# Will this change to a Trainium2 kernel pass its check?

The kernel runs 3 model parts in a row (wan, longf, mobilellm) on the 8 cores of one Trainium2 chip. It is written with Tile and Bass and kept as a source tree under src/, which a build step joins into one file. The check builds it, runs it in the instruction-level simulator with the race detector on, and compares the outputs with a reference. The source before the change passes.

## The change

~~~diff
--- a/src/common/consts.py
+++ b/src/common/consts.py
@@ -5,7 +5,7 @@
 def bufs(stages):
     last = stages[-1]
     return [
-        Buf("tables", (128, 2, 128), F32, stages[0], stages[1]),
+        Buf("tables", (128, 2, 128), F32, stages[0], "w_att"),
         Buf("ident", (128, 128), BF16, stages[0], last),
         Buf("turn", (128, 128), BF16, stages[0], last),
         Buf("half", (128, 128), BF16, stages[0], last),
--- a/src/longf/layer.py
+++ b/src/longf/layer.py
@@ -13,7 +13,8 @@
     x = a["l_x"]
     half = lambda v, t: v[:, :, TILE * t:TILE * t + TILE]
     z = [sublayer.start_sum(ctx, half(x, t), "b_o") for t in range(2)]
-    play((qkv.project(ctx), None), (beside, None))
+    project = qkv.project(ctx)
+    play((project, 1), (beside, 1), (project, 1), (beside, 1), (project, None), (beside, None))
     net.land(ctx.halo_k, nc.tensor)
     mix, x1, hid = ([a.next(n) for _ in range(2)] for n in ("l_mix", "l_x1", "l_hid"))
     look = attention.attend(ctx, mix)
--- a/src/mobilellm/sublayer.py
+++ b/src/mobilellm/sublayer.py
@@ -82,5 +82,5 @@
         cols = slice(WIDTH * c, WIDTH * c + WIDTH)
         nc.vector.tensor_add(y[:, cols], x1[:, cols], got[:, 0, :])
         done(c)
-    yield from share_and_add(ctx, "m_down", "m_part", "m_in_d", 3, product, finish, add)
+    yield from share_and_add(ctx, "m_down", "m_part", "m_in_d", 3, product, finish, add, lag=1)
 
--- a/src/schedule.py
+++ b/src/schedule.py
@@ -26,14 +26,14 @@
     arena = Arena(sbuf, [*ring_bufs(stages, "w_cross"), *consts.bufs(stages), *wan_plan.bufs(), *longf_plan.bufs(stages[0]), *mobilellm_plan.bufs(stages[0])], stages)
     ctx = Ctx(nc, tc, ins, outs, arena, Banks(psum))
     ctx.net, ctx.rank, ctx.tables = Net(tc), nc.partition_id(), Tables(nc)
-    ctx.stream = Stream(tc, arena, wan_plan.loads(ins) + longf_plan.loads(ins) + mobilellm_plan.loads(ins), "w_up.4")
+    ctx.stream = Stream(tc, arena, wan_plan.loads(ins, ctx.rank) + longf_plan.loads(ins) + mobilellm_plan.loads(ins), "w_up.4")
     holds = [nc.dram_tensor(f"y{i}_hold", shape, BF16) for i, shape in enumerate(([1024, 1536], [640, 768]))]
     with tc.manual_schedule():
         ctx.consts = consts.Consts(ctx)
         handed = []
-        wan.run(ctx, lambda c: (longf_qkv.halo_buffers(c), mobilellm.clear_first(c)), lambda: (longf_start.fetches(ctx), mobilellm_start.fetches(ctx)),
+        rest = wan.run(ctx, lambda c: (longf_qkv.halo_buffers(c), mobilellm.clear_first(c)), lambda: (longf_start.fetches(ctx), mobilellm_start.fetches(ctx)),
                 chain(longf.prepare(ctx), mobilellm.prepare(ctx)), lambda: handed.append(longf_handover.send(ctx)))
-        longf.run(ctx, handed[0], wan_output.rows(ctx), lambda: handed.append(mobilellm_handover.send_columns(ctx)))
+        longf.run(ctx, handed[0], chain(rest, wan_output.rows(ctx)), lambda: handed.append(mobilellm_handover.send_columns(ctx)))
         longf_output.rows(ctx)
         rows = mobilellm_handover.send_rows(ctx)
         h = mobilellm_handover.columns(ctx, handed[1])
--- a/src/wan/layer.py
+++ b/src/wan/layer.py
@@ -7,33 +7,34 @@
     clear_first(ctx)
     start.inputs(ctx)
     ctx.stream.ahead(3)
-    start.source_vectors(ctx)
     start.vectors(ctx)
     ctx.stream.ahead(4)
     start.memory_rows(ctx)
-    ctx.stream.ahead(3)
+    start.source_vectors(ctx)
+    ctx.stream.ahead(1)
     start.more_vectors(ctx)
     fetch_more()
     ctx.consts.cast()
     mod.activate(ctx)
+    mod.condition(ctx)
+    part, res = mod.own_part(ctx, ["w_mod_a"]), [a.next("x0h") for _ in range(2)]
     for t in range(2):
         ln1.stats(ctx, t)
-    mod.condition(ctx)
-    part = mod.own_part(ctx)
-    for t in range(2):
-        ln1.normalize(ctx, t)
-        next(part)
-    res = [a.next("x0h") for _ in range(2)]
-    ln1.residual(ctx, 0, res[0])
+    ln1.normalize(ctx, 0)
     drain(part)
-    sent = mod.post(ctx)
+    ln1.normalize(ctx, 1)
     start.products(ctx)
-    start.source_products(ctx)
-    start.rotary(ctx)
-    ln1.residual(ctx, 1, res[1])
-    mod.land(ctx, sent)
+    drain(mod.land(ctx, 0, ctx.nc.tensor))
     ln1.modulate(ctx)
     return res
+def after_keys(ctx, res):
+    start.rotary(ctx)
+    yield
+    for t in range(2):
+        ln1.residual(ctx, t, res[t])
+        yield
+    start.source_products(ctx)
+    yield
 def keys(ctx):
     a, nc, vec = ctx.arena, ctx.nc, ctx.vecs["early"]
     sq, sums = a.next("sq"), []
@@ -72,17 +73,20 @@
     yield from source.project(ctx)
     ctx.source_sent = source.send(ctx)
 def before_out(ctx):
-    mod.biases(ctx)
-    yield
+    yield from mod.own_part(ctx, ["w_mod_b.0", "w_mod_b.1"])
     yield from source.finish(ctx, ctx.source_sent)
     ctx.net.retire("source", ctx.nc.vector)
+    yield from mod.land(ctx, 24, ctx.nc.tensor)
+    mod.biases(ctx)
     yield
 def run(ctx, clear_first, fetch_more, prepare, half_done):
     a, net, nc = ctx.arena, ctx.net, ctx.nc
     ctx.k_in, ctx.v_in, ctx.sums = [a.next("k_in") for _ in range(3)], [a.next("v_in") for _ in range(3)], {}
     res = begin(ctx, clear_first, fetch_more)
-    k, v = keys(ctx), values(ctx)
-    play((k, HEADS + 2), (v, 2), (k, None), (v, None), (queries(ctx), None), (source_positions(ctx), None))
+    k, v, small = keys(ctx), values(ctx), after_keys(ctx, res)
+    play((k, 1), (small, 1), (k, HEADS + 1), (small, 1), (v, 2), (k, None), (v, None), (small, 1), (queries(ctx), None), (small, None))
+    ctx.stream.hold(net, ctx.arrivals[-1])
+    drain(source_positions(ctx))
     ctx.vecs["wan"].turn(TURN)
     proj.query_scale(ctx, "q", ctx.q_sums, a["qstat"], a["qstat_in"], a["rq"])
     pieces = before_out(ctx)
@@ -97,15 +101,16 @@
     play((look, 3))
     for t in ctx.arrivals[3:]:
         net.land(t, nc.tensor)
-    play((look, 4), (pieces, 1), (look, 3), (out[0], 1), (look, 1), (out[0], 1), (look, 1), (out[0], 1), (look, 1), (out[0], 1), (look, 1),
-         (out[0], 1), (look, 1), (out[0], 1), (pieces, 1), (look, None), (out[0], 1), (pieces, 1), (query[0], 1))
+    play((look, 2), (pieces, 1), (look, 1), (pieces, 2), (look, 1), (pieces, 1), (look, 1), (pieces, 1), (look, 1), (pieces, 2), (look, 1), (pieces, 2),
+         (look, 1), (pieces, None), (out[0], 1), (look, 1), (out[0], 1), (look, 1), (out[0], 1), (look, 1), (out[0], 1), (look, 1),
+         (out[0], 1), (look, 1), (out[0], 1), (look, None), (out[0], 1), (query[0], 1))
     for name in ("k_near", "k_far", "k_hop", "v_near", "v_far", "v_hop"):
         net.retire(name, nc.tensor)
     mix2, xb2 = [a.next("mixT") for _ in range(2)], [a.next("x2") for _ in range(2)]
     seek = [cross.attend(ctx, t, cq[t], stat[t], stat_in[t], rc[t], mix2[t]) for t in range(2)]
     out2 = [reduce.attention_out(ctx, t, "w_co", mix2[t], xb2[t], "in_co", res=xb[t], bias_row=2) for t in range(2)]
     norm = [ffn.norm(ctx, t, xb2[t]) for t in range(2)]
-    play((query[0], 1), (pieces, None), (out[1], 1), (query[0], 2), (out[1], 1), (query[0], 1), (out[1], 1), (seek[0], 1), (out[1], 1), (seek[0], 3),
+    play((query[0], 1), (out[1], 1), (query[0], 2), (out[1], 1), (query[0], 1), (out[1], 1), (seek[0], 1), (out[1], 1), (seek[0], 3),
          (out[1], 1), (seek[0], 1), (out[1], 1), (seek[0], 1), (out[1], 1), (query[1], 1), (seek[0], 1), (query[1], 2), (seek[0], None),
          (out2[0], 1), (query[1], 1), (out2[0], 1), (query[1], 1), (out2[0], 1), (seek[1], 1), (out2[0], 1),
          (seek[1], 3), (out2[0], 1), (seek[1], 1), (out2[0], 1), (seek[1], 1), (out2[0], 1), (norm[0], 1), (seek[1], 1), (norm[0], 1),
@@ -115,5 +120,7 @@
     play((up[0], 3), (out2[1], 1), (up[0], 1), (out2[1], 1), (up[0], 1), (out2[1], 1), (norm[1], 1), (up[0], 1), (norm[1], 1),
          (ffn.halve(ctx, 0, xb2[0]), None), (up[0], 1), (norm[1], 1), (up[0], 1), (norm[1], None), (up[0], None), (ffn.halve(ctx, 1, xb2[1]), None), (prepare, 1),
          (up[1], 3), (prepare, 1), (up[1], 3), (prepare, None), (up[1], None))
-    drain(ffn.down(ctx, half_done))
+    down = ffn.down(ctx, half_done)
+    play((down, 6))
+    return down
 
--- a/src/wan/mod.py
+++ b/src/wan/mod.py
@@ -14,37 +14,40 @@
     rows = ctx.arena["cond_rows"]
     ctx.tables.use(SILU)
     ctx.nc.scalar.activation(rows[:], rows[:], ACT.Silu)
-def own_part(ctx):
-    nc, a = ctx.nc, ctx.arena
-    cond, ps = a["condT"], ctx.banks.take((0,), (128, 9), F32)
-    for c in range(3):
-        w = ctx.stream.get(f"w_mod.{c}", shape=(12, 384))
+def own_part(ctx, slots):
+    nc, a, n = ctx.nc, ctx.arena, 3 * len(slots)
+    cond, ps, own, rows = a["condT"], ctx.banks.take((0,), (128, n), F32), a.next("mod_own"), a.next("mod_rows")
+    for c, slot in enumerate(slots):
+        w = ctx.stream.get(slot, shape=(12, 384))
         for j in range(3):
             accumulate(nc, ps[:, 3 * c + j:3 * c + j + 1],
                        [(w[:, k, 128 * j:128 * j + 128], cond[:, k:k + 1]) for k in range(KT)])
-        yield
-    nc.vector.tensor_add(a["mod_own"][:], ps[:], ctx.vecs["b_mod"].col("b_mod", 0, 9))
-    ps = ctx.banks.take((1,), (9, 128), F32)
-    nc.tensor.transpose(ps[:], a["mod_own"][:], ctx.consts.exact[:])
-    nc.vector.tensor_copy(a["mod_rows"][:], ps[:])
     yield
-def post(ctx):
-    dst, src = ctx.arena["mods_rows"], ctx.arena["mod_rows"]
-    return ctx.net.post("mod", lambda r: [Send(q, dst[9 * r:9 * r + 9, :], src[:], 8) for q in range(RANKS)], [dst], [src])
-def land(ctx, t):
-    nc, a = ctx.nc, ctx.arena
-    ctx.net.land(t, nc.tensor)
-    ps = ctx.banks.take((1,), (128, 72), F32)
-    nc.tensor.transpose(ps[:], a["mods_rows"][:], ctx.consts.exact[:72, :72])
-    nc.vector.tensor_copy(a["mods"][:], ps[:])
-    for i in range(2):
-        nc.vector.tensor_scalar(a["mod_plus"][:, i, :], mod(ctx, 3 * i + 1, 0, KT), 1.0, None, op0=ALU.add)
+    nc.vector.tensor_copy(own[:, 0:n], ps[:])
+    yield
+    ps = ctx.banks.take((0,), (n, 128), F32)
+    nc.tensor.transpose(ps[:], own[:, 0:n], ctx.consts.exact[:])
+    yield
+    nc.vector.tensor_copy(rows[0:n], ps[:])
+    dst = a.next("mods_rows")
+    ctx.mod_sent = n, dst, ctx.net.post(f"mod{n}", lambda r: [Send(q, dst[n * r:n * r + n, :], rows[0:n], 8) for q in range(RANKS)], [dst], [rows])
+    yield
+def land(ctx, at, engine):
+    nc, a, (n, rows, t) = ctx.nc, ctx.arena, ctx.mod_sent
+    ctx.net.land(t, engine)
+    ps = ctx.banks.take((0,), (128, RANKS * n), F32)
+    nc.tensor.transpose(ps[:], rows[0:RANKS * n], ctx.consts.exact[:RANKS * n, :RANKS * n])
+    yield
+    nc.vector.tensor_add(a["mods"][:, at:at + RANKS * n], ps[:], ctx.vecs["b_mod"].col("b_mod", at, RANKS * n))
+    i = 0 if at == 0 else 1
+    nc.vector.tensor_scalar(a["mod_plus"][:, i, :], mod(ctx, 3 * i + 1, 0, KT), 1.0, None, op0=ALU.add)
+    ctx.net.retire(f"mod{n}", nc.vector)
+    yield
 def biases(ctx):
     nc, a, vec = ctx.nc, ctx.arena, ctx.vecs["wan"]
     for i, (k, b) in enumerate(((2, "b_o"), (5, "b_down"))):
         nc.vector.scalar_tensor_tensor(a["mod_bias"][:, i, :], mod(ctx, k, 0, KT), 0.5, vec.col(b, 0, KT), op0=ALU.mult, op1=ALU.mult)
     nc.vector.tensor_scalar(a["mod_bias"][:, 2, :], vec.col("b_co", 0, KT), 0.5, None, op0=ALU.mult)
-    ctx.net.retire("mod", nc.vector)
 def mod(ctx, i, k=0, n=1):
     a = 12 * i + k
     return ctx.arena["mods"][:, a:a + n]
--- a/src/wan/plan.py
+++ b/src/wan/plan.py
@@ -1,3 +1,4 @@
+from concourse import bass
 from src.common.arena import Buf
 from src.common.stream import Load, tall
 from src.common.types import BF16, F32
@@ -6,16 +7,16 @@
 def bufs():
     s = "w_start"
     return [
-        Buf("cond_rows", (12, 128), BF16, s, s), Buf("condT", (128, 12), BF16, s, s),
-        Buf("b_vrows", (16, 128), BF16, s, s), Buf("b_vcols", (128, 16), F32, s, s),
+        Buf("cond_rows", (12, 128), BF16, s, s), Buf("condT", (128, 12), BF16, s, "w_att"),
+        Buf("b_vrows", (72, 128), BF16, s, s), Buf("b_vcols", (128, 72), F32, s, "w_att"),
         Buf("e_vrows", (24, 128), BF16, s, "w_mod"), Buf("e_vcols", (128, 24), F32, s, "w_q"),
         Buf("w_vrows", (96, 128), BF16, s, "w_mem"), Buf("w_vcols", (128, 96), F32, s, "w_down"),
-        Buf("s_vrows", (8, 128), BF16, s, "w_mod"), Buf("s_vcols", (128, 8), F32, s, "w_mem"),
+        Buf("s_vrows", (8, 128), BF16, s, "w_mem"), Buf("s_vcols", (128, 8), F32, s, "w_mem"),
         Buf("bg", (128, 12), F32, s, "w_q"), Buf("gg", (128, 2), F32, s, "w_mem"), Buf("bg_source", (128, 2), F32, s, "w_mem"),
-        Buf("mod_own", (128, 9), F32, s, "w_mod"), Buf("mod_rows", (9, 128), F32, s, "w_att"),
-        Buf("mods_rows", (72, 128), F32, s, "w_mod"), Buf("mods", (128, 72), F32, s, "w_down"),
+        Buf("mod_own", (128, 6), F32, s, "w_att", copies=2), Buf("mod_rows", (6, 128), F32, s, "w_att", copies=2),
+        Buf("mods_rows", (48, 128), F32, s, "w_att", copies=2), Buf("mods", (128, 72), F32, s, "w_down"),
         Buf("mod_plus", (128, 2, KT), F32, s, "w_up"), Buf("mod_bias", (128, 3, KT), F32, s, "w_down"),
-        Buf("x_rows", (128, 2, 1536), BF16, s, "w_mod"), Buf("n_rows", (128, 2, 1536), BF16, s, "w_mod"),
+        Buf("x_rows", (128, 2, 1536), BF16, s, "w_q"), Buf("n_rows", (128, 2, 1536), BF16, s, "w_mod"),
         Buf("bn", (128, 2, 3, 6), F32, s, s), Buf("mv", (128, 2, 2), F32, s, s),
         Buf("nT", (128, 2, KT, 128), BF16, s, "w_mod"),
         Buf("mem_rows", (128, 2, 1536), BF16, s, "w_mem"), Buf("memT", (128, KT, MEM), BF16, "w_q", "w_mem"),
@@ -23,7 +24,7 @@
         Buf("ck_sq", (128, 2, MEM), BF16, "w_mem", "w_mem"), Buf("ck_sum", (1, MEM), F32, "w_mem", "w_att"), Buf("ck_sums", (8, MEM), F32, s, "w_att"),
         Buf("x0h", (128, KT, 128), BF16, s, "w_cross", copies=2), Buf("x2h", (128, 2, KT, 128), BF16, "w_up", "w_down"),
         Buf("hT", (128, 2, KT, 128), BF16, "w_mod", "w_q"),
-        Buf("cs_rows", (128, 2, 2, 64), BF16, s, "w_mod"), Buf("cs_twice", (128, 2, 2, 128), BF16, s, "w_mod"),
+        Buf("cs_rows", (128, 2, 2, 64), BF16, s, "w_kv"), Buf("cs_twice", (128, 2, 2, 128), BF16, s, "w_kv"),
         Buf("cosT", (128, T), F32, s, "w_q"), Buf("sinT", (128, T), F32, s, "w_q"),
         Buf("xg", (128, 2, T), BF16, "w_kv", "w_q", copies=3), Buf("sq", (128, 6, T), BF16, "w_kv", "w_q"),
         Buf("t1", (128, 2, T), F32, "w_kv", "w_q", copies=2), Buf("t3", (128, 2, T), F32, "w_kv", "w_kv", copies=3),
@@ -53,17 +54,18 @@
         Buf("x3T", (128, KT, T), BF16, "w_down", "l_qkv"), Buf("x3b", (128, 8, 6, 32), BF16, "w_down", "l_att"),
         Buf("y_rows", (128, 2, 1536), BF16, "w_out", "m_out"),
     ]
-def loads(ins):
-    out = []
+def loads(ins, rank):
+    out = [Load("w_mod_a", ((0, 128, (12, 384)), None, tall(ins["wan_w_mod"], bass.ds(rank * 384, 384))))]
     def tall12(w, c, n=384):
         out.append(Load(f"{w}.{c}", ((0, 128, (12, n)), None, tall(ins["wan_" + w], slice(384 * c, 384 * c + n)))))
-    for c in range(3):
-        tall12("w_mod", c)
     for w in ("w_k", "w_v", "w_q"):
         for c in range(2):
             tall12(w, c)
     out.append(Load("w_ckv", ((0, 128, (12, 192)), None, tall(ins["wan_w_ck"], slice(0, 192))),
                     ((12 * 192, 128, (12, 192)), None, tall(ins["wan_w_cv"], slice(0, 192)))))
+    for c in range(2):
+        at = bass.ds(rank * 768 + 3072 + 384 * c, 384)
+        out.append(Load(f"w_mod_b.{c}", ((0, 128, (12, 384)), None, tall(ins["wan_w_mod"], at))))
     for w in ("w_o", "w_cq", "w_co"):
         for c in range(2):
             if w == "w_cq":
--- a/src/wan/specs.py
+++ b/src/wan/specs.py
@@ -1,7 +1,6 @@
 SIDE, GROUP, ALL = "hbm", ("core_a", "core_b"), ("core_a", "core_b", "hbm")
 def specs():
-    out = {"wan_x": (GROUP, None), "wan_cos": (GROUP, None), "wan_sin": (GROUP, None),
-           "wan_w_mod": (None, ALL), "wan_b_mod": (ALL,)}
+    out = {"wan_x": (GROUP, None), "wan_cos": (GROUP, None), "wan_sin": (GROUP, None)}
     for n in ("q", "k", "v", "cq"):
         out[f"wan_w_{n}"], out[f"wan_b_{n}"] = (None, SIDE), (SIDE,)
     out["wan_w_ck"] = out["wan_w_cv"] = (None, ALL)
~~~

## Review

The diff extends tile lifetimes in src/wan/plan.py (condT, x_rows, cs_rows, s_vrows) and moves w_mod loads. This read of plan.py asks which stages each Wan tile is given and how large each is, so that extended lifetimes can be compared with neighbours.

~~~text
$ cat -n src/wan/plan.py | sed -n '1,80p'
1	from src.common.arena import Buf
2	from src.common.stream import Load, tall
3	from src.common.types import BF16, F32
4	from src.wan.config import FF_OWN, KT, MEM, T, UP_TILES
5	STAGES = ["w_start", "w_mod", "w_kv", "w_q", "w_mem", "w_att", "w_cross", "w_ln2", "w_up", "w_down", "w_out"]
6	def bufs():
7	    s = "w_start"
8	    return [
9	        Buf("cond_rows", (12, 128), BF16, s, s), Buf("condT", (128, 12), BF16, s, s),
10	        Buf("b_vrows", (16, 128), BF16, s, s), Buf("b_vcols", (128, 16), F32, s, s),
11	        Buf("e_vrows", (24, 128), BF16, s, "w_mod"), Buf("e_vcols", (128, 24), F32, s, "w_q"),
12	        Buf("w_vrows", (96, 128), BF16, s, "w_mem"), Buf("w_vcols", (128, 96), F32, s, "w_down"),
13	        Buf("s_vrows", (8, 128), BF16, s, "w_mod"), Buf("s_vcols", (128, 8), F32, s, "w_mem"),
14	        Buf("bg", (128, 12), F32, s, "w_q"), Buf("gg", (128, 2), F32, s, "w_mem"), Buf("bg_source", (128, 2), F32, s, "w_mem"),
15	        Buf("mod_own", (128, 9), F32, s, "w_mod"), Buf("mod_rows", (9, 128), F32, s, "w_att"),
16	        Buf("mods_rows", (72, 128), F32, s, "w_mod"), Buf("mods", (128, 72), F32, s, "w_down"),
17	        Buf("mod_plus", (128, 2, KT), F32, s, "w_up"), Buf("mod_bias", (128, 3, KT), F32, s, "w_down"),
18	        Buf("x_rows", (128, 2, 1536), BF16, s, "w_mod"), Buf("n_rows", (128, 2, 1536), BF16, s, "w_mod"),
19	        Buf("bn", (128, 2, 3, 6), F32, s, s), Buf("mv", (128, 2, 2), F32, s, s),
20	        Buf("nT", (128, 2, KT, 128), BF16, s, "w_mod"),
21	        Buf("mem_rows", (128, 2, 1536), BF16, s, "w_mem"), Buf("memT", (128, KT, MEM), BF16, "w_q", "w_mem"),
22	        Buf("ck_part", (128, 2, MEM), BF16, "w_mem", "w_att"), Buf("cv_part", (128, 2, 192), BF16, "w_mem", "w_att"),
23	        Buf("ck_sq", (128, 2, MEM), BF16, "w_mem", "w_mem"), Buf("ck_sum", (1, MEM), F32, "w_mem", "w_att"), Buf("ck_sums", (8, MEM), F32, s, "w_att"),
24	        Buf("x0h", (128, KT, 128), BF16, s, "w_cross", copies=2), Buf("x2h", (128, 2, KT, 128), BF16, "w_up", "w_down"),
25	        Buf("hT", (128, 2, KT, 128), BF16, "w_mod", "w_q"),
26	        Buf("cs_rows", (128, 2, 2, 64), BF16, s, "w_mod"), Buf("cs_twice", (128, 2, 2, 128), BF16, s, "w_mod"),
27	        Buf("cosT", (128, T), F32, s, "w_q"), Buf("sinT", (128, T), F32, s, "w_q"),
28	        Buf("xg", (128, 2, T), BF16, "w_kv", "w_q", copies=3), Buf("sq", (128, 6, T), BF16, "w_kv", "w_q"),
29	        Buf("t1", (128, 2, T), F32, "w_kv", "w_q", copies=2), Buf("t3", (128, 2, T), F32, "w_kv", "w_kv", copies=3),
30	        Buf("kstat", (128, T), F32, "w_kv", "w_q"), Buf("kstat_in", (128, T), F32, s, "w_kv"),
31	        Buf("rk", (128, T), F32, "w_kv", "w_att", copies=2),
32	        Buf("qstat", (128, 2), F32, s, "w_down"), Buf("qstat_in", (128, 2), F32, s, "w_down"), Buf("rq", (128, 2), F32, s, "w_down"),
33	        Buf("ck", (128, 6, MEM), BF16, s, "w_ln2"), Buf("cv", (128, 2, 768), BF16, s, "w_ln2"),
34	        Buf("k_own", (128, 6, T), BF16, "w_kv", "w_att"), Buf("k_in", (128, 6, T), BF16, s, "w_att", copies=3),
35	        Buf("v_own", (128, 2, 768), BF16, "w_kv", "w_att"), Buf("v_in", (128, 2, 768), BF16, s, "w_att", copies=3),
36	        Buf("qT", (128, 6, T), BF16, "w_q", "w_att"),
37	        Buf("p", (128, 1024), BF16, "w_att", "w_ln2", copies=3),
38	        Buf("pT", (128, 8, 128), BF16, "w_att", "w_ln2", copies=2),
39	        Buf("st", (128, 8), F32, s, "w_down", copies=6),
40	        Buf("mixT", (128, 6, 128), BF16, "w_att", "w_up", copies=2),
41	        Buf("x1", (128, KT, 128), BF16, "w_att", "w_ln2", copies=2), Buf("x2", (128, KT, 128), BF16, "w_cross", "w_up", copies=2),
42	        Buf("part", (128, 4, 128), BF16, "w_att", "w_down", copies=6),
43	        Buf("in_o", (128, 4, 128), BF16, "w_q", "w_cross", copies=6),
44	        Buf("in_co", (128, 4, 128), BF16, "w_att", "w_up", copies=6),
45	        Buf("in_down", (128, 4, 128), BF16, "w_ln2", "w_down", copies=6),
46	        Buf("cqT", (128, 6, 128), BF16, "w_att", "w_ln2", copies=2), Buf("csq", (128, 6, 128), BF16, "w_att", "w_cross", copies=1),
47	        Buf("cstat", (128, 1), F32, s, "w_down", copies=2), Buf("cstat_in", (128, 1), F32, s, "w_down", copies=2),
48	        Buf("rc", (128, 1), F32, s, "w_down", copies=2),
49	        Buf("mean", (128, 128), F32, "w_ln2", "w_up", copies=2), Buf("rstd", (128, 128), F32, "w_ln2", "w_up", copies=2),
50	        Buf("sq2", (128, KT, 128), BF16, "w_ln2", "w_up"),
51	        Buf("h2T", (128, 2, KT, 128), BF16, "w_ln2", "w_up"),
52	        Buf("hid", (128, UP_TILES, T), BF16, "w_up", "w_down"),
53	        Buf("x3T", (128, KT, T), BF16, "w_down", "l_qkv"), Buf("x3b", (128, 8, 6, 32), BF16, "w_down", "l_att"),
54	        Buf("y_rows", (128, 2, 1536), BF16, "w_out", "m_out"),
55	    ]
56	def loads(ins):
57	    out = []
58	    def tall12(w, c, n=384):
59	        out.append(Load(f"{w}.{c}", ((0, 128, (12, n)), None, tall(ins["wan_" + w], slice(384 * c, 384 * c + n)))))
60	    for c in range(3):
61	        tall12("w_mod", c)
62	    for w in ("w_k", "w_v", "w_q"):
63	        for c in range(2):
64	            tall12(w, c)
65	    out.append(Load("w_ckv", ((0, 128, (12, 192)), None, tall(ins["wan_w_ck"], slice(0, 192))),
66	                    ((12 * 192, 128, (12, 192)), None, tall(ins["wan_w_cv"], slice(0, 192)))))
67	    for w in ("w_o", "w_cq", "w_co"):
68	        for c in range(2):
69	            if w == "w_cq":
70	                tall12(w, c)
71	            else:
72	                out.append(Load(f"{w}.{c}", ((0, 128, (6, 768)), None, tall(ins["wan_" + w], slice(768 * c, 768 * c + 768)))))
73	    for c in range(6):
74	        tall12("w_up", c, min(384, FF_OWN - 384 * c))
75	    down = ins["wan_w_down"]
76	    for c in range(6):
77	        cols = slice(256 * c, 256 * c + 256)
78	        out.append(Load(f"w_down.{c}", ((0, 128, (17, 256)), None, tall(down[0:17 * 128, :], cols)),
79	                        ((17 * 256, 64, (256,)), None, down[17 * 128:FF_OWN, cols])))
80	    return out
~~~

plan.py gives n_rows and nT the stages w_start to w_mod, mv w_start, xg, sq, t1 and t3 from w_kv, and mod_rows already to w_att. The diff's after_keys now issues residual, rotary and source_products late. This read asks which tiles ln1 reads and writes in stats, normalize, residual and modulate, and with which engine.

~~~text
$ cat -n src/wan/ln1.py | sed -n '1,60p'
1	from src.common.norms import row_stats
2	from src.common.transpose import rows_to_cols
3	from src.common.types import ACT, ALU
4	from src.wan.config import EPS, KT
5	from src.wan.mod import mod
6	RING = (4, 5, 6, 7)
7	def stats(ctx, t):
8	    row_stats(ctx, ctx.arena["mv"][:, t, :], ctx.arena["bn"][:, t], ctx.arena["x_rows"][:, t, :], EPS)
9	def normalize(ctx, t):
10	    nc, a = ctx.nc, ctx.arena
11	    x, n, mv, nT = a["x_rows"], a["n_rows"], a["mv"], a["nT"]
12	    nc.vector.tensor_scalar(n[:, t, :], x[:, t, :], mv[:, t, 0:1], mv[:, t, 1:2], op0=ALU.subtract, op1=ALU.mult)
13	    rows_to_cols(ctx, RING, n[:, t], KT, lambda k0, m, ps: nc.vector.tensor_copy(nT[:, t, k0:k0 + m, :], ps[:, :, :]), 6)
14	def residual(ctx, t, half_res):
15	    nc = ctx.nc
16	    rows_to_cols(ctx, RING, ctx.arena["x_rows"][:, t], KT, lambda k0, m, ps: nc.scalar.mul(half_res[:, k0:k0 + m, :], ps[:, :, :], 0.5), 6)
17	def modulate(ctx):
18	    nc, a = ctx.nc, ctx.arena
19	    nT, h, plus = a["nT"], a["hT"], a["mod_plus"]
20	    for k in range(KT):
21	        if k % 3 == 2:
22	            nc.scalar.activation(h[:, :, k, :], nT[:, :, k, :], ACT.Identity, bias=mod(ctx, 0, k), scale=plus[:, 0, k:k + 1])
23	        else:
24	            nc.vector.tensor_scalar(h[:, :, k, :], nT[:, :, k, :], plus[:, 0, k:k + 1], mod(ctx, 0, k), op0=ALU.mult, op1=ALU.add)
~~~

The printed stages in plan.py and the diff's longer last stages need a rule for placement. src/wan/plan.py imports Buf from src/common/arena.py, so this read asks how the arena turns first and last stages into offsets.

~~~text
$ cat -n src/common/arena.py | sed -n '1,75p'
1	from dataclasses import dataclass
2	from concourse import bass, mybir
3	BANK = 2048
4	LIMIT = 212_800
5	@dataclass(frozen=True)
6	class Buf:
7	    name: str
8	    shape: tuple
9	    dtype: object
10	    first: str
11	    last: str
12	    copies: int = 1
13	    @property
14	    def slot_bytes(self):
15	        n = 1
16	        for d in self.shape[1:]:
17	            n *= d
18	        return -(-n * mybir.dt.size(self.dtype) // 32) * 32
19	    @property
20	    def bytes(self):
21	        return self.slot_bytes * self.copies
22	def place(bufs, stages):
23	    at = {s: i for i, s in enumerate(stages)}
24	    span = {b.name: (at[b.first], at[b.last]) for b in bufs}
25	    long = lambda b: 1 + span[b.name][1] - span[b.name][0]
26	    for key in (lambda b: -b.bytes * long(b), lambda b: -b.bytes * long(b) ** 2, lambda b: -b.bytes * long(b) ** 0.5,
27	                lambda b: (-long(b), -b.bytes), lambda b: -b.bytes, lambda b: (span[b.name][0], -b.bytes)):
28	        placed, lost = _lowest(sorted(bufs, key=key), span)
29	        if not lost:
30	            return placed
31	    raise AssertionError(f"SBUF plan: no room for {lost}")
32	def _lowest(bufs, span):
33	    placed = {}
34	    for b in bufs:
35	        lo, hi = span[b.name]
36	        assert lo <= hi, b.name
37	        taken = sorted((placed[o.name], placed[o.name] + o.bytes) for o in bufs
38	                       if o.name in placed and span[o.name][0] <= hi and lo <= span[o.name][1])
39	        off = 0
40	        for a, z in taken:
41	            if off + b.bytes <= a:
42	                break
43	            off = max(off, z)
44	        if off + b.bytes > LIMIT:
45	            return placed, b.name
46	        placed[b.name] = off
47	    return placed, None
48	class Arena:
49	    def __init__(self, pool, bufs, stages):
50	        self.pool, self.bufs = pool, {b.name: b for b in bufs}
51	        assert len(self.bufs) == len(bufs), "two buffers of one name"
52	        self.offsets, self.made, self.turn = place(bufs, stages), {}, {}
53	    def __getitem__(self, name):
54	        if name not in self.made:
55	            self.made[name] = self.next(name)
56	        return self.made[name]
57	    def next(self, name):
58	        b = self.bufs[name]
59	        turn = self.turn[name] = self.turn.get(name, -1) + 1
60	        off = self.offsets[name] + b.slot_bytes * (turn % b.copies)
61	        return self.pool.tile(list(b.shape), b.dtype, name=f"{name}_{turn}", offset=off)
62	class Banks:
63	    def __init__(self, pool):
64	        self.pool, self.turn, self.count = pool, {}, 0
65	    def take(self, ring, shape, dtype):
66	        turn = self.turn[ring] = self.turn.get(ring, -1) + 1
67	        self.count += 1
68	        bank = ring[turn % len(ring)]
69	        return self.pool.tile(list(shape), dtype, name=f"ps{self.count}", offset=bank * BANK)
~~~

The diff moves source_vectors, source_products and rotary in src/wan/layer.py. This read of start.py asks which tiles and PSUM banks those functions use and which queue each load rides on.

~~~text
$ cat -n src/wan/start.py | sed -n '1,80p'
1	from src.common.fetch import fetch
2	from src.common.transpose import rows_to_cols
3	from src.common.vectors import Vectors
4	from src.wan.config import KT
5	RING = (4, 5, 6, 7)
6	def inputs(ctx):
7	    nc, a, ins = ctx.nc, ctx.arena, ctx.ins
8	    fetch(ctx, nc.sync, "cond", [(a["cond_rows"][:], ins["wan_cond"].rearrange("o (t p) -> (o t) p", p=128))], [a["cond_rows"]])
9	    x = a["x_rows"]
10	    fetch(ctx, nc.scalar, "x", [(x[:, t, :], ins["wan_x"][128 * t:128 * t + 128, :]) for t in range(2)], [x])
11	    ctx.vecs["b_mod"] = Vectors(ctx, "b_", [("b_mod", ins["wan_b_mod"])], nc.scalar)
12	def vectors(ctx):
13	    ctx.vecs["early"] = Vectors(ctx, "e_", [(n, ctx.ins["wan_" + n]) for n in ("b_q", "b_k", "g_qn", "g_kn")], ctx.nc.scalar)
14	    a = ctx.arena
15	    fetch(ctx, ctx.nc.scalar, "cs", [(a["cs_rows"][:, i], ctx.ins[n].rearrange("(t p) e -> p t e", p=128)) for i, n in enumerate(("wan_cos", "wan_sin"))], [a["cs_rows"]])
16	def source_vectors(ctx):
17	    ctx.vecs["source"] = Vectors(ctx, "s_", [(n, ctx.ins["wan_" + n]) for n in ("b_ck", "g_ckn", "g_cqn")], ctx.nc.scalar)
18	def more_vectors(ctx):
19	    names = ["b_cq", "b_v", "b_cv", "b_o", "b_co", "b_down", "b_up"]
20	    ctx.vecs["wan"] = Vectors(ctx, "w_", [(n, ctx.ins["wan_" + n]) for n in names], ctx.nc.sync)
21	def products(ctx):
22	    v = ctx.vecs["early"]
23	    v.turn(RING)
24	    ctx.nc.vector.tensor_mul(ctx.arena["bg"][:, 0:12], v.col("b_q", 0, 12), v.col("g_qn", 0, 12))
25	def source_products(ctx):
26	    nc, a, v = ctx.nc, ctx.arena, ctx.vecs["source"]
27	    v.turn(RING)
28	    nc.vector.tensor_mul(a["gg"][:], v.col("g_ckn", 0, 2), v.col("g_cqn", 0, 2))
29	    nc.vector.tensor_mul(a["bg_source"][:], v.col("b_ck", 0, 2), a["gg"][:])
30	def rotary(ctx):
31	    nc, a = ctx.nc, ctx.arena
32	    rows, twice = a["cs_rows"], a["cs_twice"]
33	    for i in range(2):
34	        dup = twice[:, i].rearrange("p t (e two) -> p t e two", two=2)
35	        nc.gpsimd.tensor_copy(dup, rows[:, i].unsqueeze(3).broadcast_to([128, 2, 64, 2]))
36	    for i in range(2):
37	        out = a[("cosT", "sinT")[i]]
38	        for t in range(2):
39	            rows_to_cols(ctx, RING, twice[:, i, t, :], 1, lambda k0, n, ps: nc.vector.tensor_copy(out[:, 128 * t:128 * t + 128], ps[:, 0, :]))
40	def memory_rows(ctx):
41	    rows = ctx.arena["mem_rows"]
42	    fetch(ctx, ctx.nc.sync, "mem", [(rows[:], ctx.ins["wan_mem"].rearrange("(t p) d -> p t d", p=128))], [rows])
43	def memory(ctx):
44	    nc, a = ctx.nc, ctx.arena
45	    for t in range(2):
46	        cols = a["memT"][:, :, 128 * t:128 * t + 128]
47	        rows_to_cols(ctx, RING, a["mem_rows"][:, t], KT, lambda k0, n, ps: nc.scalar.copy(cols[:, k0:k0 + n, :], ps[:, :, :]), 6)
48	        yield
~~~

ln1.py shows residual reading x_rows and normalize reading mv; start.py shows rotary reading cs_rows and source_products turning the s_ vectors; arena.py keeps tiles on separate bytes where their stage spans meet, so the program order has to be compared with the stages. This read of layer.py, a file of the diff, asks in what order keys, values, queries and source_positions use their tiles.

~~~text
$ cat -n src/wan/layer.py | sed -n '1,80p'
1	from src.common.order import drain, play
2	from src.wan import attention, cross, ffn, ln1, mod, proj, reduce, source, start
3	from src.wan.config import HEADS, T
4	from src.wan.proj import TURN
5	def begin(ctx, clear_first, fetch_more):
6	    a = ctx.arena
7	    clear_first(ctx)
8	    start.inputs(ctx)
9	    ctx.stream.ahead(3)
10	    start.source_vectors(ctx)
11	    start.vectors(ctx)
12	    ctx.stream.ahead(4)
13	    start.memory_rows(ctx)
14	    ctx.stream.ahead(3)
15	    start.more_vectors(ctx)
16	    fetch_more()
17	    ctx.consts.cast()
18	    mod.activate(ctx)
19	    for t in range(2):
20	        ln1.stats(ctx, t)
21	    mod.condition(ctx)
22	    part = mod.own_part(ctx)
23	    for t in range(2):
24	        ln1.normalize(ctx, t)
25	        next(part)
26	    res = [a.next("x0h") for _ in range(2)]
27	    ln1.residual(ctx, 0, res[0])
28	    drain(part)
29	    sent = mod.post(ctx)
30	    start.products(ctx)
31	    start.source_products(ctx)
32	    start.rotary(ctx)
33	    ln1.residual(ctx, 1, res[1])
34	    mod.land(ctx, sent)
35	    ln1.modulate(ctx)
36	    return res
37	def keys(ctx):
38	    a, nc, vec = ctx.arena, ctx.nc, ctx.vecs["early"]
39	    sq, sums = a.next("sq"), []
40	    def done(j, xg):
41	        t3 = a.next("t3")
42	        proj.rope(ctx, xg, lambda t1, t2: nc.vector.tensor_add(t3[:], t1[:], t2[:]))
43	        sums.append(t3)
44	    yield from proj.heads(ctx, "w_k", lambda k: a["hT"][:, :, k, :], lambda i: vec.col("g_kn", i), lambda i: a["bg"][:, 6 + i:7 + i],
45	                          lambda i: vec.col("b_k", i), sq, done)
46	    t = proj.post_key_sums(ctx, "kstat", sq, "kstat", "kstat_in")
47	    yield
48	    rk = a.next("rk")
49	    proj.key_scale(ctx, "kstat", t, "kstat", "kstat_in", rk)
50	    wide = rk[:].unsqueeze(1).broadcast_to([128, 2, T])
51	    for j in range(3):
52	        nc.vector.tensor_mul(a["k_own"][:, 2 * j:2 * j + 2, :], sums[j][:], wide)
53	    ctx.k_sent = ctx.net.gather("k", *ctx.k_in, a["k_own"])
54	    yield
55	def values(ctx):
56	    a = ctx.arena
57	    yield from proj.values(ctx, "w_v", lambda t, k: a["hT"][:, t, k, :], a["v_own"])
58	    ctx.v_sent = ctx.net.gather("v", *ctx.v_in, a["v_own"])
59	    yield
60	def queries(ctx):
61	    a, nc, vec = ctx.arena, ctx.nc, ctx.vecs["early"]
62	    sq = a.next("sq")
63	    def done(j, xg):
64	        proj.rope(ctx, xg, lambda t1, t2: nc.vector.tensor_add(a["qT"][:, 2 * j:2 * j + 2, :], t1[:], t2[:]))
65	    yield from proj.heads(ctx, "w_q", lambda k: a["hT"][:, :, k, :], lambda i: vec.col("g_qn", i), lambda i: a["bg"][:, i:i + 1],
66	                          lambda i: vec.col("b_q", i), sq, done)
67	    ctx.q_sums = proj.row_sums(ctx, TURN, "q", sq, a["qstat"], a["qstat_in"], [slice(0, 128), slice(128, 256)])
68	    ctx.arrivals = [*ctx.net.forward(ctx.k_sent), *ctx.net.forward(ctx.v_sent)]
69	    yield
70	def source_positions(ctx):
71	    yield from start.memory(ctx)
72	    yield from source.project(ctx)
73	    ctx.source_sent = source.send(ctx)
74	def before_out(ctx):
75	    mod.biases(ctx)
76	    yield
77	    yield from source.finish(ctx, ctx.source_sent)
78	    ctx.net.retire("source", ctx.nc.vector)
79	    yield
80	def run(ctx, clear_first, fetch_more, prepare, half_done):
~~~

arena.py showed no readiness check between stages, and the diff makes tables in consts.py end with w_att. This read asks what consts.py puts in tables, and whether the exact matrix used by the mod transposes is part of it.

~~~text
$ cat -n src/common/consts.py | sed -n '1,60p'
1	import numpy as np
2	from src.common.arena import Buf
3	from src.common.fetch import fetch
4	from src.common.types import ALU, BF16, F32
5	def bufs(stages):
6	    last = stages[-1]
7	    return [
8	        Buf("tables", (128, 2, 128), F32, stages[0], stages[1]),
9	        Buf("ident", (128, 128), BF16, stages[0], last),
10	        Buf("turn", (128, 128), BF16, stages[0], last),
11	        Buf("half", (128, 128), BF16, stages[0], last),
12	        Buf("ones", (128, 128), BF16, stages[0], last),
13	        Buf("exact_ones", (8, 128), F32, stages[0], last),
14	        Buf("values", (128, 16), F32, stages[0], last),
15	    ]
16	class Consts:
17	    def __init__(self, ctx):
18	        nc, arena = ctx.nc, ctx.arena
19	        table = np.zeros((128, 2, 128), np.float32)
20	        table[np.arange(128), 0, np.arange(128)] = 1.0
21	        even = np.arange(0, 128, 2)
22	        table[even + 1, 1, even] = -1.0
23	        table[even, 1, even + 1] = 1.0
24	        self.stage = arena["tables"]
25	        fetch(ctx, nc.sync, "tables", [(self.stage[:], nc.inline_tensor(table, name="pair_tables")[:, :, :])], [self.stage])
26	        self.ident, self.turn, self.ones, self.half = (arena[n] for n in ("ident", "turn", "ones", "half"))
27	        self.exact_ones = arena["exact_ones"]
28	        nc.gpsimd.memset(self.ones[:], 1.0)
29	        nc.gpsimd.memset(self.exact_ones[:], 1.0)
30	        self.nc, self.values, self.known = nc, arena["values"], {}
31	        self.exact = self.stage[:, 0, :]
32	    def cast(self):
33	        self.nc.vector.tensor_copy(self.ident[:], self.stage[:, 0, :])
34	        self.nc.vector.tensor_copy(self.turn[:], self.stage[:, 1, :])
35	        self.nc.vector.tensor_scalar(self.half[:], self.stage[:, 0, :], 0.5, None, op0=ALU.mult)
36	    def value(self, x):
37	        if x not in self.known:
38	            at = self.known[x] = len(self.known)
39	            self.nc.gpsimd.memset(self.values[:, at:at + 1], x)
40	        at = self.known[x]
41	        return self.values[:, at:at + 1]
~~~

The diff adds a call of stream.hold, net.retire with the names mod3 and mod6, and stream.get with new slots; net.post now sends blocks of n rows. This search asks where Net and Stream define these, and where hold, exact and b_mod are used across src.

~~~text
$ grep -rnE 'class Net|class Stream|class Vectors|def (hold|ahead|get|post|land|retire|condition|finish|fetch|share_and_add|play|specs|tall)\b|\.hold\(|\.exact|"b_mod"|after_own|x_rows"|bass\.ds|w_mod|wan_b_mod|"tables"' src
src/wan/reduce.py:16:    def finish(c, part, ps):
src/wan/start.py:9:    x = a["x_rows"]
src/wan/start.py:11:    ctx.vecs["b_mod"] = Vectors(ctx, "b_", [("b_mod", ins["wan_b_mod"])], nc.scalar)
src/wan/source.py:41:def finish(ctx, sent):
src/wan/source.py:45:    nc.tensor.matmul(ps[:], ctx.consts.exact_ones[:RANKS, :], a["ck_sums"][:], start=True, stop=True)
src/wan/plan.py:5:STAGES = ["w_start", "w_mod", "w_kv", "w_q", "w_mem", "w_att", "w_cross", "w_ln2", "w_up", "w_down", "w_out"]
src/wan/plan.py:11:        Buf("e_vrows", (24, 128), BF16, s, "w_mod"), Buf("e_vcols", (128, 24), F32, s, "w_q"),
src/wan/plan.py:13:        Buf("s_vrows", (8, 128), BF16, s, "w_mod"), Buf("s_vcols", (128, 8), F32, s, "w_mem"),
src/wan/plan.py:15:        Buf("mod_own", (128, 9), F32, s, "w_mod"), Buf("mod_rows", (9, 128), F32, s, "w_att"),
src/wan/plan.py:16:        Buf("mods_rows", (72, 128), F32, s, "w_mod"), Buf("mods", (128, 72), F32, s, "w_down"),
src/wan/plan.py:18:        Buf("x_rows", (128, 2, 1536), BF16, s, "w_mod"), Buf("n_rows", (128, 2, 1536), BF16, s, "w_mod"),
src/wan/plan.py:20:        Buf("nT", (128, 2, KT, 128), BF16, s, "w_mod"),
src/wan/plan.py:25:        Buf("hT", (128, 2, KT, 128), BF16, "w_mod", "w_q"),
src/wan/plan.py:26:        Buf("cs_rows", (128, 2, 2, 64), BF16, s, "w_mod"), Buf("cs_twice", (128, 2, 2, 128), BF16, s, "w_mod"),
src/wan/plan.py:61:        tall12("w_mod", c)
src/wan/mod.py:7:def condition(ctx):
src/wan/mod.py:12:    ctx.vecs["b_mod"].turn(RING)
src/wan/mod.py:21:        w = ctx.stream.get(f"w_mod.{c}", shape=(12, 384))
src/wan/mod.py:26:    nc.vector.tensor_add(a["mod_own"][:], ps[:], ctx.vecs["b_mod"].col("b_mod", 0, 9))
src/wan/mod.py:28:    nc.tensor.transpose(ps[:], a["mod_own"][:], ctx.consts.exact[:])
src/wan/mod.py:31:def post(ctx):
src/wan/mod.py:34:def land(ctx, t):
src/wan/mod.py:38:    nc.tensor.transpose(ps[:], a["mods_rows"][:], ctx.consts.exact[:72, :72])
src/wan/ffn.py:66:    def finish(c, part, ps):
src/wan/specs.py:2:def specs():
src/wan/specs.py:4:           "wan_w_mod": (None, ALL), "wan_b_mod": (ALL,)}
src/wan/ln1.py:8:    row_stats(ctx, ctx.arena["mv"][:, t, :], ctx.arena["bn"][:, t], ctx.arena["x_rows"][:, t, :], EPS)
src/wan/ln1.py:11:    x, n, mv, nT = a["x_rows"], a["n_rows"], a["mv"], a["nT"]
src/wan/ln1.py:16:    rows_to_cols(ctx, RING, ctx.arena["x_rows"][:, t], KT, lambda k0, m, ps: nc.scalar.mul(half_res[:, k0:k0 + m, :], ps[:, :, :], 0.5), 6)
src/mobilellm/start.py:17:    fetch(ctx, nc.sync, "m_edge", [(edge[:], src[bass.ds(ctx.rank, 1), :, :].rearrange("o p c -> (o p) c"))], [edge])
src/mobilellm/sublayer.py:19:    def finish(c, part, ps):
src/mobilellm/sublayer.py:52:    def finish(c, gate_ps, up_ps):
src/mobilellm/sublayer.py:77:    def finish(c, part, ps):
src/mobilellm/specs.py:2:def specs():
src/common/stream.py:15:class Stream:
src/common/stream.py:27:    def ahead(self, n=1):
src/common/stream.py:34:    def hold(self, net, t):
src/common/stream.py:39:    def get(self, name, off=0, parts=128, shape=None):
src/common/stream.py:50:def tall(src, cols):
src/common/order.py:8:def play(*steps):
(56 lines in all)
~~~

consts.py shows exact is a slice of tables, with a lifetime the diff carries to w_att; layer.py shows the key, query and source order; the printed lines lack class Net and its own post and land. stream.py line 34 defines hold. This read asks how stream slots, hold and get are ordered.

~~~text
$ cat -n src/common/stream.py | sed -n '1,60p'
1	from src.common.arena import Buf
2	from src.common.types import BF16
3	SLOT = 4608
4	SLOTS, MORE = 10, 3
5	def ring_bufs(stages, more_from):
6	    return [Buf("ring", (128, SLOT), BF16, stages[0], stages[-1], copies=SLOTS), Buf("ring_more", (128, SLOT), BF16, more_from, stages[-1], copies=MORE)]
7	class Load:
8	    def __init__(self, name, *parts):
9	        self.name, self.parts = name, parts
10	    def issue(self, tc, slot, sem):
11	        with tc.tile_critical(done={(sem, 16 * len(self.parts)): [slot]}):
12	            for where, cols, src in self.parts:
13	                dst = view(slot, *where)
14	                tc.nc.sync.dma_start(out=dst if cols is None else dst[:, :, cols], in_=src).then_inc(sem, 16)
15	class Stream:
16	    def __init__(self, tc, arena, loads, grow_at):
17	        self.tc, self.arena, self.loads = tc, arena, list(loads)
18	        self.issued, self.slots = 0, {}
19	        self.sems = [tc.alloc_semaphore(f"ring{i}") for i in range(SLOTS + MORE)]
20	        self.order, turn = [], 0
21	        names = [load.name for load in self.loads]
22	        for n in range(len(names)):
23	            at = n - names.index(grow_at)
24	            joined = at >= 0 and at % (SLOTS + MORE) < MORE
25	            self.order.append(SLOTS + at % (SLOTS + MORE) if joined else turn % SLOTS)
26	            turn += not joined
27	    def ahead(self, n=1):
28	        for _ in range(min(n, len(self.loads) - self.issued)):
29	            load, place = self.loads[self.issued], self.order[self.issued]
30	            slot = self.arena.next("ring" if place < SLOTS else "ring_more")
31	            load.issue(self.tc, slot, self.sems[place])
32	            self.issued += 1
33	            self.slots[load.name] = slot
34	    def hold(self, net, t):
35	        here = net.local("held")
36	        with self.tc.tile_critical(done={(here, 1): []}):
37	            self.tc.nc.sync.wait_ge(t.line.recv, t.arrive)
38	            self.tc.nc.sync.nop().then_inc(here, 1)
39	    def get(self, name, off=0, parts=128, shape=None):
40	        while name not in self.slots:
41	            self.ahead()
42	        return view(self.slots[name], off, parts, shape)
43	def view(slot, off, parts, shape):
44	    n = 1
45	    for d in shape:
46	        n *= d
47	    assert off + n <= SLOT, (off, shape)
48	    flat = slot[0:parts, off:off + n]
49	    return flat if len(shape) == 1 else flat.rearrange("p (a b) -> p a b", a=shape[0])
50	def tall(src, cols):
51	    return src.rearrange("(k p) n -> p k n", p=128)[:, :, cols]
~~~

rotary runs in the diff's first small step, after one step of keys, and layer.py shows keys rope through proj.rope. This search asks in which functions cosT and sinT are read, where each generator yields in proj, and which PSUM rings proj takes.

~~~text
$ grep -rnE '.*' src/wan/proj.py
1:from src.common.matmul import accumulate, parts
2:from src.common.norms import column_sums, rsqrt
3:from src.common.types import ACT, ALU, F32
4:from src.wan.config import D, EPS, HEADS, KT, SCALE, T
5:ACC, TURN = (0, 1, 2, 3), (4, 5, 6, 7)
6:def heads(ctx, weight, src, gain, bias_gain, bias, sq, done):
7:    nc, late = ctx.nc, None
8:    for i in range(HEADS):
9:        w = ctx.stream.get(f"{weight}.{i // 3}", shape=(12, 384))
10:        at = 128 * (i % 3)
11:        ps = ctx.banks.take(ACC, (128, T), F32)
12:        pieces = len(src(0).shape) - 1
13:        accumulate(nc, ps[:] if pieces == 1 else parts(ps[:], 2), [(w[:, k, at:at + 128], src(k)) for k in range(KT)])
14:        if i % 2 == 0:
15:            xg = ctx.arena.next("xg")
16:        nc.scalar.activation(xg[:, i % 2, :], ps[:], ACT.Identity, bias=bias_gain(i), scale=gain(i))
17:        nc.scalar.activation(sq[:, i, :], ps[:], ACT.Square, bias=bias(i))
18:        if late is not None:
19:            done(*late)
20:        late = (i // 2, xg) if i % 2 else None
21:        yield
22:    done(*late)
23:    yield
24:def rope(ctx, xg, emit):
25:    nc, a = ctx.nc, ctx.arena
26:    cos, sin = (a[n][:].unsqueeze(1).broadcast_to([128, 2, T]) for n in ("cosT", "sinT"))
27:    t1, t2 = a.next("t1"), a.next("t1")
28:    nc.vector.tensor_mul(t1[:], xg[:], cos)
29:    ps = ctx.banks.take(TURN, (128, 2, T), F32)
30:    for j in range(2):
31:        nc.tensor.matmul(ps[:, j, :], ctx.consts.turn[:], xg[:, j, :], start=True, stop=True)
32:    nc.vector.tensor_mul(t2[:], ps[:], sin)
33:    emit(t1, t2)
34:def post_key_sums(ctx, name, sq, stat, stat_in):
35:    nc, a = ctx.nc, ctx.arena
36:    ps = ctx.banks.take(ACC, (128, T), F32)
37:    column_sums(ctx, ps[:], [sq[:, i, :] for i in range(HEADS)])
38:    nc.scalar.copy(a[stat][:], ps[:])
39:    return ctx.net.swap(name, a[stat_in], a[stat])
40:def key_scale(ctx, name, t, stat, stat_in, out):
(67 lines in all)
~~~

stream.py shows hold waits on a line's recv on the sync queue and signals a local semaphore; proj.py shows rope reads cosT, first run in the third heads step, after rotary at one step. This search asks where Net defines local, land, retire, post and forward, and where hold is already called.

~~~text
$ grep -rnE '^class Net|def (local|land|retire|post|forward|gather|swap|share|line|room)|\.hold\(|clear|local\(|\.ahead\(|retire\(' src
src/wan/proj.py:34:def post_key_sums(ctx, name, sq, stat, stat_in):
src/wan/proj.py:44:    ctx.net.retire(name, nc.vector)
src/wan/proj.py:57:    ctx.net.retire(name, nc.vector)
src/wan/layer.py:5:def begin(ctx, clear_first, fetch_more):
src/wan/layer.py:7:    clear_first(ctx)
src/wan/layer.py:9:    ctx.stream.ahead(3)
src/wan/layer.py:12:    ctx.stream.ahead(4)
src/wan/layer.py:14:    ctx.stream.ahead(3)
src/wan/layer.py:78:    ctx.net.retire("source", ctx.nc.vector)
src/wan/layer.py:80:def run(ctx, clear_first, fetch_more, prepare, half_done):
src/wan/layer.py:83:    res = begin(ctx, clear_first, fetch_more)
src/wan/layer.py:103:        net.retire(name, nc.tensor)
src/wan/mod.py:31:def post(ctx):
src/wan/mod.py:34:def land(ctx, t):
src/wan/mod.py:47:    ctx.net.retire("mod", nc.vector)
src/mobilellm/layer.py:13:def clear_first(ctx):
src/mobilellm/layer.py:36:        net.retire(name, nc.tensor)
src/mobilellm/layer.py:38:    net.retire("m_kv", nc.tensor)
src/schedule.py:34:        wan.run(ctx, lambda c: (longf_qkv.halo_buffers(c), mobilellm.clear_first(c)), lambda: (longf_start.fetches(ctx), mobilellm_start.fetches(ctx)),
src/schedule.py:42:            ctx.stream.ahead(99)
src/schedule.py:49:        ctx.net.retire(name, nc.sync)
src/common/stream.py:35:        here = net.local("held")
src/common/stream.py:41:            self.ahead()
src/common/exchange.py:30:class Net:
src/common/exchange.py:37:    def local(self, name):
src/common/exchange.py:41:    def line(self, name):
src/common/exchange.py:44:    def post(self, name, table, dsts, srcs, after=None, line=None):
src/common/exchange.py:53:        posted = self.local("posted")
src/common/exchange.py:67:    def land(self, t, engine):
src/common/exchange.py:68:        here = self.local(f"here_{engine.engine.name}")
src/common/exchange.py:74:    def retire(self, name, engine):
src/common/exchange.py:76:        gone = self.local(f"gone_{engine.engine.name}")
src/common/exchange.py:81:    def swap(self, name, dst, src, line=None):
src/common/exchange.py:89:    def gather(self, name, near, far, hop, src):
src/common/exchange.py:92:    def forward(self, gathered):
src/common/residual.py:1:def share_and_add(ctx, name, part_buf, recv_buf, chunks, product, finish, add, lag=3):
src/common/residual.py:11:        net.retire(f"{name}.{c}", ctx.nc.vector)
src/longf/layer.py:28:        net.retire(name, nc.tensor)
src/longf/sublayer.py:26:    net.retire(name, nc.vector)
src/build.py:86:        if isinstance(n, ast.Attribute) and isinstance(n.value, ast.Name) and n.value.id in self.modules and not local(n.value.id):
(42 lines in all)
~~~

The search printed no caller of hold in src before the change, so the diff's call is new, and it placed local, post, land, retire and forward in src/common/exchange.py, lines 30 to 92. This read asks what recv counts a held wait can meet and what a retire clears or recycles.

~~~text
$ cat -n src/common/exchange.py | sed -n '24,103p'
24	    leave: int
25	    dsts: list
26	    srcs: list
27	def _mask(full, n):
28	    bits = [b for b in range(16) if full >> b & 1][:n]
29	    return sum(1 << b for b in bits)
30	class Net:
31	    def __init__(self, tc):
32	        self.tc, self.nc, self.open, self.shared = tc, tc.nc, {}, {}
33	        self.lines, self.turn, self.pairs = 0, 0, [[], []]
34	    def _peer(self, arm, rank, to, n):
35	        p = get_cc_xor_peer_info(arm.logical, rank ^ to, node_id_4=arm.node_id_4)
36	        return dict(pid=p.peer_pid, routing_id=p.peer_routing_id, dma_engine_mask=_mask(p.peer_dma_mask, n))
37	    def local(self, name):
38	        if name not in self.shared:
39	            self.shared[name] = self.tc.alloc_semaphore("net_" + name)
40	        return self.shared[name]
41	    def line(self, name):
42	        self.lines += 1
43	        return Line(*(self.tc.alloc_semaphore(f"{name}{self.lines}_{end}", fresh=True) for end in ("recv", "sent")))
44	    def post(self, name, table, dsts, srcs, after=None, line=None):
45	        nc = self.nc
46	        sends = {r: table(r) for r in range(RANKS)}
47	        arrive = {r: sum(s.count(q) for q in sends for s in sends[q] if s.to == r) for r in range(RANKS)}
48	        leave = {r: sum(s.count(r) for s in sends[r]) for r in range(RANKS)}
49	        line = line or self.line(name)
50	        all_in, all_out = max(arrive.values()), max(leave.values())
51	        line.arrived, line.left = line.arrived + all_in, line.left + all_out
52	        t = Transfer(line, line.arrived, line.left, dsts, srcs)
53	        posted = self.local("posted")
54	        with self.tc.tile_critical(done={(posted, 1): srcs + dsts}):
55	            if after is not None:
56	                nc.gpsimd.wait_ge(after.line.recv, after.arrive)
57	            for arm in nc.gpsimd.switch_core_id(n=N_ARMS):
58	                r = arm.logical % RANKS
59	                for s in sends[r]:
60	                    nc.gpsimd.remote_dma(s.out, s.src, remote_sem=line.recv, local_sem=line.sent, **self._peer(arm, r, s.to, s.count(r)))
61	                for sem, short in ((line.recv, all_in - arrive[r]), (line.sent, all_out - leave[r])):
62	                    if short:
63	                        nc.gpsimd.sem_inc(sem, short)
64	            nc.gpsimd.nop().then_inc(posted, 1)
65	        self.open[name] = t
66	        return t
67	    def land(self, t, engine):
68	        here = self.local(f"here_{engine.engine.name}")
69	        with self.tc.tile_critical(done={(here, 1): t.dsts}):
70	            engine.wait_ge(t.line.recv, t.arrive)
71	            engine.clobber_nop([engine.lower_ap(d if _is_ap(d) else d[:]) for d in t.dsts])
72	            engine.nop().then_inc(here, 1)
73	        t.dsts = []
74	    def retire(self, name, engine):
75	        t = self.open.pop(name)
76	        gone = self.local(f"gone_{engine.engine.name}")
77	        with self.tc.tile_critical(done={(gone, 1): t.srcs}):
78	            engine.wait_ge(t.line.sent, t.leave)
79	            engine.clobber_nop([engine.lower_ap(s if _is_ap(s) else s[:]) for s in t.srcs])
80	            engine.nop().then_inc(gone, 1)
81	    def swap(self, name, dst, src, line=None):
82	        return self.post(name, lambda r: [Send(r ^ 1, dst[:], src[:])], [dst], [src], line=line)
83	    def pair_lines(self, n):
84	        mine = self.pairs[self.turn]
85	        self.turn = 1 - self.turn
86	        while len(mine) < n:
87	            mine.append(self.line("pair"))
88	        return mine[:n]
89	    def gather(self, name, near, far, hop, src):
90	        return (name, far, hop, self.post(name + "_near", lambda r: [Send(r ^ 2, near[:], src[:])], [near], [src]),
91	                self.post(name + "_far", lambda r: [Send(r ^ 4, far[:], src[:])], [far], [src]))
92	    def forward(self, gathered):
93	        name, far, hop, near_t, far_t = gathered
94	        hop_t = self.post(name + "_hop", lambda r: [Send(r ^ 2, hop[:], far[:])], [hop], [far], after=far_t)
95	        return near_t, far_t, hop_t
96	    def all_gather(self, name, dst, src):
97	        return self.post(name, lambda r: [Send(q, dst[:, r], src[:]) for q in range(RANKS)], [dst], [src])
98	def _is_ap(x):
99	    return hasattr(x, "ap")
~~~

The lines read of exchange.py show no clear of recv, a fresh line for each post that is not passed one, and retire waiting on sent, so the held wait meets one total. own_part and land now keep bank 0 across yields beside attention. This search asks which bank rings src/wan and others take, and which tiles start at l_qkv while down's tail remains.

~~~text
$ grep -rnE '(ACC|RING|TURN|SCORES|BANKS|MIX|OUT|TALL|RINGS?|[A-Z]+) ?(, [A-Z]+)* = \(+[0-9]|banks\.take\([^AT]|"l_(in|x|qkv)", "l_|"w_down", "l_|^STAGES' src
src/wan/proj.py:5:ACC, TURN = (0, 1, 2, 3), (4, 5, 6, 7)
src/wan/proj.py:48:    ps = ctx.banks.take(ring, (128, len(tokens)), F32)
src/wan/reduce.py:5:ACC = (0, 1)
src/wan/cross.py:9:S, TR, AV, ACC = (4, 5, 6, 7), (3,), (2,), (0, 1)
src/wan/cross.py:41:        ps[u], st[u] = ctx.banks.take(S, (128, 2, 256), F32), a.next("st")
src/wan/output.py:8:            ps = ctx.banks.take((4, 5, 6, 7), (128, 6, 128), BF16)
src/wan/start.py:5:RING = (4, 5, 6, 7)
src/wan/source.py:6:ACC = (0, 1, 2, 3)
src/wan/source.py:44:    ps = ctx.banks.take((3,), (128, MEM), F32)
src/wan/plan.py:5:STAGES = ["w_start", "w_mod", "w_kv", "w_q", "w_mem", "w_att", "w_cross", "w_ln2", "w_up", "w_down", "w_out"]
src/wan/plan.py:53:        Buf("x3T", (128, KT, T), BF16, "w_down", "l_qkv"), Buf("x3b", (128, 8, 6, 32), BF16, "w_down", "l_att"),
src/wan/mod.py:6:RING = (4, 5, 6, 7)
src/wan/mod.py:9:    ps = ctx.banks.take(RING, (128, 12), BF16)
src/wan/mod.py:19:    cond, ps = a["condT"], ctx.banks.take((0,), (128, 9), F32)
src/wan/mod.py:27:    ps = ctx.banks.take((1,), (9, 128), F32)
src/wan/mod.py:37:    ps = ctx.banks.take((1,), (128, 72), F32)
src/wan/attention.py:7:S, TR, AV = (4, 6), (3,), (2,)
src/wan/attention.py:13:        ps[u] = ctx.banks.take(S, (128, 1024), F32)
src/wan/ffn.py:9:ACC = (0, 1, 2, 3, 4, 5, 6, 7)
src/wan/ffn.py:15:    ps = ctx.banks.take((3,), (128, 128), F32)
src/wan/ffn.py:24:    ps = ctx.banks.take((3,), (128, 128), F32)
src/wan/ln1.py:6:RING = (4, 5, 6, 7)
src/mobilellm/handover.py:21:    ps = ctx.banks.take((0, 1), (128, T), F32)
src/mobilellm/plan.py:5:STAGES = ["m_in", "m_qkv", "m_att", "m_o", "m_norm", "m_ff", "m_down", "m_out"]
src/mobilellm/sublayer.py:8:ACC = (0, 1, 2)
src/mobilellm/sublayer.py:38:        ps = ctx.banks.take((4, 5, 6), (128, m, T), BF16)
src/mobilellm/sublayer.py:61:            ps = ctx.banks.take((0, 1, 2, 3, 4, 5, 6, 7), (128, 4, T), F32)
src/mobilellm/attention.py:6:S, TR, AV = (4, 5, 6, 7), (2, 3), (0, 1)
src/mobilellm/attention.py:14:        ps[h] = ctx.banks.take(S, (T, KEYS), F32)
src/mobilellm/qkv.py:5:ACC, TR = (0, 1), (2, 3)
src/common/transpose.py:6:        ps = ctx.banks.take(ring, (128, n, p), BF16)
src/common/vectors.py:21:        ps = self.ctx.banks.take(ring, (128, 128), BF16)
src/common/layernorm.py:6:    ps = ctx.banks.take(ring, (128, t), F32)
src/common/layernorm.py:13:    ps = ctx.banks.take(ring, (128, t), F32)
src/common/exchange.py:5:GROUPS = (2, 4, 6)
src/common/softmax.py:20:    ps = ctx.banks.take(ring, (128, len(blocks), m), BF16)
src/longf/output.py:7:        ps = ctx.banks.take((4, 5, 6, 7), (TILE, KT, 128), BF16)
src/longf/layer.py:27:    for name in ("l_in", "l_k", "l_v"):
src/longf/plan.py:5:STAGES = ["l_in", "l_qkv", "l_att", "l_o", "l_up", "l_down", "l_out"]
src/longf/plan.py:10:        Buf("l_in", (128, 5, KT, 32), BF16, "w_kv", "l_in"), Buf("l_x", (128, KT, T), BF16, "l_in", "l_o"),
(49 lines in all)
~~~

The last search shows the banks: src/wan/attention.py takes rings that start at banks 2, 3, 4 and 6, and its (128, 1024) F32 tiles at 4 and 6 fill two banks each; source.py line 44 takes 3, and the mod pieces in the diff take 0. It did not show whether l_qkv tiles share bytes with in_down, part or x2h, nor the lag steps in down, so that stays open. Does the changed kernel pass the check?

## Verdict

1. The change splits the modulation product into w_mod_a and w_mod_b, delays rotary, residual and source_products, and lets the end of down run inside longf. 2. Lifetimes: arena.py lines 34-46 separate tiles by stage span. Rotary runs before the first rope (proj.py lines 18-26). Both residuals (ln1.py line 16) precede queries, within x_rows to w_q. The s_ vectors last to w_mem. exact is a slice of tables (consts.py line 31); tables, condT, b_vcols and mods_rows reach w_att, where the pieces end. 3. Room: LIMIT is 212800; the full sum including longf and mobilellm tiles was not worked out, so refusal for memory is likely absent, not excluded. 4. Columns: 3 per rank times 8 gives 0-23, and 6 per rank times 8 from 24 gives 24-71, matching offsets 3072 = 24 * 128 and 768 = 6 * 128. 5. Banks: the pieces keep bank 0 across yields; wan attention covers banks 2 to 7. 6. Semaphores: post makes a fresh line when none is passed (exchange.py lines 41-49), with no clear in the lines read. hold makes sync wait for the last hop; w_ckv, eighth of the 3+4+1 loads issued ahead, is already issued, so no cycle is seen. 7. Open and heaviest: whether the last steps of down meet l_qkv tiles over in_down, part or x2h, whether six steps reach half_done, and lag=1. These likely come out well.

Forecast: passes.

## The check

~~~text
tile_stack_wan_longf_mobilellm.py: 52 modules, 1930 lines
Relative error of output 0 in the simulator: 4.532e-03
Relative error of output 1 in the simulator: 7.582e-03
Relative error of output 2 in the simulator: 7.756e-03
1 passed
~~~

## What the pass rests on

The run printed a pass with relative errors up to 7.756e-03. The delayed residual reads x_rows while key tiles are being made, so its last stage w_q carries much of the safety. This search asks how lib/concourse/tile.py treats a tile made over an older tile that is still to be read.

~~~text
$ grep -rnE 'tile slot|manual_schedule|released|stale|conflicting with|implicit.*release|overlap' lib/concourse/tile.py
(library or docs, not printed)
~~~

The search pointed into lib/concourse/tile.py at lines 78, 596, 751, 2147, 2149 and 2724, which did not say what happens to a tile overlaid before its last read. This search asks how docs treat a tile made over an older tile that is still to be read, since the forecast must tell a build cycle from a failed read.

~~~text
$ grep -rnE 'offset=|tile slot|deadlock|potentially conflicting|releas(e|ed) (of|when|before|at)|last (use|reader|access)' docs
(library or docs, not printed)
~~~

The search pointed to line 48 of docs/trainium-docs/programming-models/02-tile.md: tiles placed by offset may overlap, and the first write of a tile waits for the last use of those written before it on the same bytes. Does ending x_rows with w_mod leave residual reading bytes of another tile?

The last stage w_q of x_rows in the changed kernel keeps its 6144 bytes per partition apart from tiles that begin with w_kv. In the changed kernel after_keys runs both residuals after key projection has begun, through rows_to_cols on x_rows. Ending x_rows with w_mod, as before the change, lets the arena put tiles such as xg, sq, t1 or k_own on those bytes. Keys or values write them, then the transposes should read bytes last written through another tensor.

~~~diff
--- a/src/wan/plan.py
+++ b/src/wan/plan.py
@@ -16,7 +16,7 @@
         Buf("mod_own", (128, 6), F32, s, "w_att", copies=2), Buf("mod_rows", (6, 128), F32, s, "w_att", copies=2),
         Buf("mods_rows", (48, 128), F32, s, "w_att", copies=2), Buf("mods", (128, 72), F32, s, "w_down"),
         Buf("mod_plus", (128, 2, KT), F32, s, "w_up"), Buf("mod_bias", (128, 3, KT), F32, s, "w_down"),
-        Buf("x_rows", (128, 2, 1536), BF16, s, "w_q"), Buf("n_rows", (128, 2, 1536), BF16, s, "w_mod"),
+        Buf("x_rows", (128, 2, 1536), BF16, s, "w_mod"), Buf("n_rows", (128, 2, 1536), BF16, s, "w_mod"),
         Buf("bn", (128, 2, 3, 6), F32, s, s), Buf("mv", (128, 2, 2), F32, s, s),
         Buf("nT", (128, 2, KT, 128), BF16, s, "w_mod"),
         Buf("mem_rows", (128, 2, 1536), BF16, s, "w_mem"), Buf("memT", (128, KT, MEM), BF16, "w_q", "w_mem"),
~~~

The build likely succeeds, and the run likely stops with a bad read, "potentially conflicting with", in the transpose of x_rows called by residual, naming a tile that begins with w_kv.

~~~text
tile_stack_wan_longf_mobilellm.py: 52 modules, 1930 lines
E   concourse.bass_interp.DeadlockException: Deadlock detected!
E   Tile t3_0_1658 (needed by I-1666, InstTensorTensor from src/wan/layer.py:43) is waiting for a slot of tag 'offset=152832 bytes=2048 bufs=1 align_bytes=32' of pool 'arena' (bufs=1); live tiles on the bytes of that tag's free slots: x_rows_0_147.
E   Tile ps31_3144 (needed by I-3145, InstMatmult from src/common/transpose.py:8) is waiting for a slot of tag 'offset=8192 bytes=2048 bufs=1 align_bytes=32' of pool 'banks' (bufs=1); all of that tag's slots are held by ps21_1702.
E   If the tiles on a line above must be live at the same time, raise bufs= for their tag or give some of them another tag.
E   If tiles on the same bytes must be live at the same time, give one of them other bytes, for example with offset= or a larger ring window.
Core 0 deadlocked waiting for tile slot t3_0_1658 (space=SB, bytes=262144, tag=Some("offset=152832 bytes=2048 bufs=1 align_bytes=32_arena_95")) in I-1666
Core 0 deadlocked waiting for tile slot ps31_3144 (space=PSUM, bytes=262144, tag=Some("offset=8192 bytes=2048 bufs=1 align_bytes=32_banks_98")) in I-3145
(cores stuck: [0]; every core's waits and its program are in check.log)
1 failed
~~~

## Why

After the change both residuals read x_rows late: the first is issued after t3_0 is written in keys. The kernel passed with x_rows kept to w_q. With only that stage set back to w_mod, Tile's scheduler deadlocked: t3_0 (src/wan/layer.py:43) waited for bytes of the live x_rows_0. The runs do not isolate the other lifetimes, bank 0, hold or the tail of down.

The forecast slipped in letting keys or values overwrite x_rows before the residuals. Per docs/trainium-docs/programming-models/02-tile.md, a tile placed by offset gets its first write only after the last use of whichever tiles were written before it on the same bytes.

With x_rows planned to a stage that covered its last residual read the kernel passed; with its stage ending before that read, t3 shared its bytes and the build deadlocked.

Read before the verdict: src/wan/plan.py:1-80, src/wan/ln1.py:1-60, src/common/arena.py:1-75, src/wan/start.py:1-80, src/wan/layer.py:1-80, src/common/consts.py:1-60, src/common/stream.py:1-60, src/common/exchange.py:24-103.
